# Will this change to a Trainium2 kernel pass its check?

The kernel runs 3 model parts in a row (gptneo, yuan, nllbd) on the 8 cores of one Trainium2 chip. It is written with Tile and Bass and kept as a source tree under src/, which a build step joins into one file. The check builds it, runs it in the instruction-level simulator with the race detector on, and compares the outputs with a reference. The source before the change passes.

## The change

~~~diff
--- a/src/common/layout.py
+++ b/src/common/layout.py
@@ -13,21 +13,22 @@
     "hid": (116 * K, 2 * K, "up", "down"),
     "part": (118 * K, 4 * K, "down", "sum0"),
     **{f"w_{n}": (128 * K + 8 * K * i, 8 * K, "load", "qkv") for i, n in enumerate("qkv")},
-    "y0_t": (104 * K, 4 * K, "qkv", "qkv"),
-    "sq_junk": (108 * K, 4 * K, "qkv", "qkv"),
-    "qk_s": (112 * K, 2 * K, "qkv", "rope"),
-    "qk_cos": (114 * K, 2 * K, "qkv", "rope"),
-    "qk_sin": (116 * K, 2 * K, "qkv", "rope"),
-    "qk_rot": (118 * K, 2 * K, "qkv", "rope"),
-    **{f"k_raw{i}": (152 * K + 8 * K * i, 8 * K, "load", "keys1") for i in range(3)},
-    **{f"k_raw{i}": (56 * K - 8 * K * (i - 3), 8 * K, "keys0", "keys2") for i in range(3, 8)},
-    **{f"k_t{i}": (64 * K + 8 * K * i, 8 * K, "keys0" if i < 5 else "keys2", "keys2") for i in range(8)},
+    "y0_t": (112 * K, 4 * K, "qkv", "qkv"),
+    "sq_junk": (116 * K, 4 * K, "qkv", "qkv"),
+    "qk_s": (116 * K, 2 * K, "rope", "rope"),
+    "qk_cos": (118 * K, 2 * K, "rope", "rope"),
+    "qk_sin": (120 * K, 2 * K, "rope", "rope"),
+    "qk_rot": (122 * K, 2 * K, "rope", "rope"),
+    **{f"k_raw{i}": (152 * K + 8 * K * i, 8 * K, "load", "keys0") for i in range(3)},
+    **{f"k_raw{i}": (56 * K - 8 * K * (i - 3), 8 * K, "keys0", "keys1") for i in (3, 4)},
+    **{f"k_raw{i}": (152 * K + 8 * K * (i - 5), 8 * K, "sum0", "keys2") for i in (5, 6, 7)},
+    **{f"k_t{i}": (64 * K + 8 * K * i, 8 * K, "keys0" if i < 5 else "keys1" if i < 6 else "keys2", "keys2") for i in range(8)},
     "s_t": (112 * K, 1 * K, "probs", "probs"),
     "p": (113 * K, 1 * K, "probs", "probs"),
-    "spread": (160 * K, 4 * K, "keys2", "probs"),
-    "p_blk": (164 * K, 4 * K, "probs", "values"),
-    "zeros": (159 * K, 1 * K, "keys2", "final"),
-    **{f"v_raw{i}": (8 * K * i, 8 * K, "qkv" if i < 3 else "probs", "values") for i in range(8)},
+    "spread": (148 * K, 4 * K, "rope", "probs"),
+    "p_blk": (118 * K, 4 * K, "probs", "values"),
+    "zeros": (205 * K + 512, 1 * K, "load", "final"),
+    **{f"v_raw{i}": (8 * K * i, 8 * K, "qkv", "values") for i in range(8)},
     "w_o": (128 * K, 8 * K, "keys2", "sum1"),
     "mix_t": (125 * K + 512, 512, "values", "part"),
     "yo_part0": (32 * K, 2 * K, "part", "sum1"),
@@ -41,7 +42,7 @@
     "mem_t": (118 * K, 6 * K, "memory", "ln2"),
     "kc_t": (124 * K, 768, "cross", "cross"),
     "vc": (124 * K + 768, 768, "cross", "crossmix"),
-    "rows3": (152 * K, 6 * K, "keys2", "final"),
+    "rows3": (152 * K, 6 * K, "probs", "final"),
     "xn3": (0, 2 * K, "self", "mlp"),
     "h3": (2 * K, 2 * K, "self", "mlp"),
     "q3_t": (4 * K, 256, "self", "cross"),
@@ -57,14 +58,14 @@
     "res_b": (16 * K, 2 * K, "mlp", "mlp"),
     "x_blk": (203 * K, 512, "load", "sum0"),
     "y0_blk": (203 * K + 512, 512, "sum0", "qkv"),
-    "y0_own": (203 * K, 512, "qkv", "selfmix"),
+    "y0_own": (203 * K, 512, "qkv", "crossmix"),
     "y1_blk0": (204 * K, 256, "sum1", "sum1"),
-    "y1_blk1": (204 * K + 256, 256, "sum1", "self"),
-    "v_new": (205 * K + 512, 1 * K, "qkv", "probs"),
-    "q_bf": (123 * K, 512, "qkv", "rope"),
+    "y1_blk1": (204 * K + 256, 256, "sum1", "crossmix"),
+    "v_new": (206 * K + 512, 1 * K, "qkv", "probs"),
+    "q_bf": (124 * K, 512, "rope", "rope"),
     "q_t": (204 * K + 512, 512, "qkv", "keys2"),
-    "pv_new": (124 * K, 512, "probs", "values"),
-    "dot_junk": (123 * K + 512, 512, "qkv", "rope"),
+    "pv_new": (122 * K, 512, "probs", "values"),
+    "dot_junk": (124 * K + 512, 512, "rope", "rope"),
     "stat": (205 * K, 256, "load", "final"),
     "rx_gptneo_parts": (176 * K, 4 * K, "load", "final"),
     "rx_gptneo_y": (180 * K, 4 * K, "load", "final"),
@@ -92,8 +93,8 @@
     "vec_rows1": (122 * K + 512, 256, "load", "load"),
     "gains_b": (122 * K + 768, 96, "load", "load"),
     "trig_b": (123 * K, 256, "load", "load"),
-    "vec_rows3": (158 * K, 256, "keys2", "probs"),
-    "gains3_b": (158 * K + 256, 96, "keys2", "probs"),
+    "vec_rows3": (158 * K, 256, "probs", "probs"),
+    "gains3_b": (158 * K + 256, 96, "probs", "probs"),
 }
 BANKS = {
     "vec_t1": (2, 1, "load", "load"),
@@ -136,28 +137,28 @@
     "s3_1": (0, 1, "selfmix", "selfmix"),
     "p3_t": (1, 1, "selfmix", "selfmix"),
     "mix3": (2, 1, "selfmix", "selfmix"),
-    "y1b": (3, 1, "selfmix", "selfmix"),
+    "y1b": (4, 1, "crossmix", "crossmix"),
     "c_t0": (0, 1, "cross", "cross"),
     "c_t1": (1, 1, "cross", "cross"),
     "cq": (3, 1, "cross", "cross"),
     "cs_0": (0, 1, "crossmix", "crossmix"),
-    "cs_1": (4, 1, "cross", "crossmix"),
+    "cs_1": (1, 1, "crossmix", "crossmix"),
     "cp_t": (5, 1, "crossmix", "crossmix"),
     "cmix": (3, 1, "crossmix", "crossmix"),
-    "m_t0": (1, 1, "mlp", "mlp"),
+    "m_t0": (0, 1, "mlp", "mlp"),
     "m_t1": (2, 1, "mlp", "mlp"),
     "hid3_0": (3, 1, "mlp", "mlp"),
     "hid3_1": (4, 1, "mlp", "mlp"),
     "part3_0": (5, 1, "mlp", "mlp"),
-    "part3_1": (0, 1, "mlp", "mlp"),
+    "part3_1": (1, 1, "mlp", "mlp"),
     "blk3": (1, 1, "final", "final"),
+    "warm_qkv": (1, 1, "keys1", "keys1"),
     "warm_v": (1, 1, "values", "values"),
     "warm_part": (1, 1, "part", "part"),
     "warm_ln1": (5, 1, "ln1", "ln1"),
     "warm_soft": (4, 1, "selfmix", "selfmix"),
     "warm_mix": (5, 1, "selfmix", "selfmix"),
     "warm_csoft": (2, 1, "crossmix", "crossmix"),
-    "warm_cmix": (1, 1, "crossmix", "crossmix"),
     "warm_ln3": (3, 1, "ln3", "ln3"),
     "warm_last": (2, 1, "final", "final"),
 }
--- a/src/nllbd/weights.py
+++ b/src/nllbd/weights.py
@@ -22,13 +22,12 @@
     _attention(env, "w_q", "w_k", "w_v")
 def second(env, arrived):
     env.stream.hold(arrived)
-    env.w_o3 = _full(env, "w_o", "w_o3")
     env.mem = env.sbuf("mem", [P, RT, D])
     env.stream.load(env.mem, env.ins["nllbd_mem"][:, :].rearrange("(r p) d -> p r d", p=P))
-    _attention(env, "w_cq")
+    env.w_o3 = _full(env, "w_o", "w_o3")
+    _attention(env, "w_ck", "w_cv", "w_cq")
 def third(env, arrived):
     env.stream.hold(arrived)
-    _attention(env, "w_ck", "w_cv")
     env.w_co3 = _full(env, "w_co", "w_co3")
     env.w_up3 = env.sbuf("w_up3", [P, KT, HID])
     env.stream.load(env.w_up3, _rows(env, "w_up"))
--- a/src/schedule.py
+++ b/src/schedule.py
@@ -15,39 +15,37 @@
         qkv.loads(env)
         consts.own_columns(env, k)
         consts.build(env, k)
+        prepare(env, k)
         h = prologue.norm(env, k)
         k.vecs1.finish(k)
         consts.trig(env, k)
         hid = up.run(env, k, h)
         part = down.run(env, hid)
-        for c in range(3, 8):
+        for c in (3, 4):
             cache.load(c)
         parts = combine.send(env, xch, part)
         for c in range(3):
             cache.turn(c)
+        for c in (5, 6, 7):
+            cache.load(c)
         y0 = combine.total(env, k, xch, parts)
-        cache.turn(3)
+        for c in (3, 4, 5):
+            cache.turn(c)
+        for c in range(6):
+            vals.load(c)
+        warm(env, k, "warm_qkv", 8)
         q = qkv.run(env, k, y0)
-        for c in range(3):
-            vals.load(c)
         outproj.own_columns(env, y0)
         probs.prepare(env, k)
-        prepare(env, k)
-        cache.turn(4)
+        outproj.loads(env)
+        for c in (6, 7):
+            vals.load(c)
+            cache.turn(c)
+        env.stream.store(env.outs[0][:, :], y0[:].rearrange("p r f -> p (r f)"))
+        s_t = scores.begin(env)
+        for c in range(8):
+            scores.chunk(env, q, cache, s_t, c)
         nllbd_weights.small(env, k)
-        s_t = scores.begin(env)
-        for c in range(4):
-            scores.chunk(env, q, cache, s_t, c)
-        for c in range(5, 8):
-            cache.turn(c)
-            scores.chunk(env, q, cache, s_t, c - 1)
-        scores.chunk(env, q, cache, s_t, 7)
-        for c in range(3, 6):
-            vals.load(c)
-        outproj.loads(env)
-        for c in range(6, 8):
-            vals.load(c)
-        env.stream.store(env.outs[0][:, :], y0[:].rearrange("p r f -> p (r f)"))
         p = probs.run(env, k, q, s_t)
         k.gains3.finish()
         k.vecs3.finish(k)
@@ -55,25 +53,25 @@
         mix = vals.run(p)
         sent0 = outproj.partial(env, xch, mix, 0)
         part1 = outproj.partial_sums(env, mix, 1)
-        warm(env, k, "warm_part", 8)
+        warm(env, k, "warm_part", 12)
         y1 = outproj.total(env, k, xch, sent0, 0)
         sent1 = outproj.send(xch, part1, 1)
         nllbd_weights.second(env, y1)
-        warm(env, k, "warm_ln1", 26)
+        warm(env, k, "warm_ln1", 22)
         res, heads = selfattn.run(env, k, xch, y1)
         mem = memory.turn(env, k)
+        warm(env, k, "warm_mix", 6)
         nllbd_weights.third(env, heads)
-        y1b = outproj.total(env, k, xch, sent1, 1)
-        warm(env, k, "warm_mix", 4)
         selfattn.finish(env, k, res, heads)
         memory.keys_values(env, k, mem)
         heads = cross.run(env, k, xch, res, mem)
+        y1b = outproj.total(env, k, xch, sent1, 1)
         for i, y in enumerate((y1, y1b)):
             env.stream.store(env.outs[1][:, i * 1024 : (i + 1) * 1024], y[:].rearrange("p r f -> p (r f)"))
-        warm(env, k, "warm_cmix", 10)
+        warm(env, k, "warm_csoft", 12)
         cross.finish(env, k, res, heads)
         warm(env, k, "warm_ln3", 9)
         part = mlp.run(env, k, res)
-        warm(env, k, "warm_last", 10)
+        warm(env, k, "warm_last", 13)
         final.run(env, k, xch, part)
 
--- a/src/yuan/values.py
+++ b/src/yuan/values.py
@@ -25,7 +25,7 @@
                         mix[:, i, :, :].rearrange("p a h -> p (a h)"), self.raw[c][:, i % CHUNK, u, :],
                         p.blk[:, u, i, :], start=False, stop=u == U - 1, skip_group_check=True,
                     )
-            if c > 2:
+            if 2 < c < CHUNKS - 1:
                 warm(self.env, self.k, "warm_v", 5)
         mix_t = self.env.sbuf("mix_t", [P, HEADS, P])
         nc.vector.tensor_copy(out=mix_t[:], in_=by_head)
~~~

## Review

The diff moves many SBUF offsets and phases in src/common/layout.py, such as y0_t, sq_junk, k_raw, spread, zeros and v_new. This look reads the first part of that table, from its head, to find out what the phase names mean, in which order they run, and which other tiles lie on the bytes that the moved tiles take.

~~~text
$ cat -n src/common/layout.py | sed -n '1,80p'
1	K = 1024
2	STAGES = (
3	    "load", "norm", "up", "down", "keys0", "sum0", "keys1", "qkv", "rope", "keys2", "probs", "values", "part", "sum1",
4	    "ln1", "self", "selfmix", "memory", "ln2", "cross", "crossmix", "ln3", "mlp", "final",
5	)
6	BUFFERS = {
7	    **{f"g_up{i}": (8 * K * i, 8 * K, "load", "up") for i in range(4)},
8	    **{f"g_down{i}": (32 * K + 8 * K * i, 8 * K, "load", "down") for i in range(4)},
9	    "x0": (104 * K, 2 * K, "load", "norm"),
10	    "x1": (106 * K, 2 * K, "load", "norm"),
11	    "xn": (108 * K, 4 * K, "norm", "norm"),
12	    "h": (112 * K, 4 * K, "norm", "up"),
13	    "hid": (116 * K, 2 * K, "up", "down"),
14	    "part": (118 * K, 4 * K, "down", "sum0"),
15	    **{f"w_{n}": (128 * K + 8 * K * i, 8 * K, "load", "qkv") for i, n in enumerate("qkv")},
16	    "y0_t": (104 * K, 4 * K, "qkv", "qkv"),
17	    "sq_junk": (108 * K, 4 * K, "qkv", "qkv"),
18	    "qk_s": (112 * K, 2 * K, "qkv", "rope"),
19	    "qk_cos": (114 * K, 2 * K, "qkv", "rope"),
20	    "qk_sin": (116 * K, 2 * K, "qkv", "rope"),
21	    "qk_rot": (118 * K, 2 * K, "qkv", "rope"),
22	    **{f"k_raw{i}": (152 * K + 8 * K * i, 8 * K, "load", "keys1") for i in range(3)},
23	    **{f"k_raw{i}": (56 * K - 8 * K * (i - 3), 8 * K, "keys0", "keys2") for i in range(3, 8)},
24	    **{f"k_t{i}": (64 * K + 8 * K * i, 8 * K, "keys0" if i < 5 else "keys2", "keys2") for i in range(8)},
25	    "s_t": (112 * K, 1 * K, "probs", "probs"),
26	    "p": (113 * K, 1 * K, "probs", "probs"),
27	    "spread": (160 * K, 4 * K, "keys2", "probs"),
28	    "p_blk": (164 * K, 4 * K, "probs", "values"),
29	    "zeros": (159 * K, 1 * K, "keys2", "final"),
30	    **{f"v_raw{i}": (8 * K * i, 8 * K, "qkv" if i < 3 else "probs", "values") for i in range(8)},
31	    "w_o": (128 * K, 8 * K, "keys2", "sum1"),
32	    "mix_t": (125 * K + 512, 512, "values", "part"),
33	    "yo_part0": (32 * K, 2 * K, "part", "sum1"),
34	    "yo_part1": (34 * K, 2 * K, "part", "sum1"),
35	    "w_o3": (64 * K, 16 * K, "part", "selfmix"),
36	    "w_co3": (80 * K, 16 * K, "part", "crossmix"),
37	    "w_up3": (96 * K, 8 * K, "part", "mlp"),
38	    "w_down3": (104 * K, 8 * K, "part", "mlp"),
39	    **{f"w_att3_{i}": (136 * K + 2 * K * i, 2 * K, "values", "cross") for i in range(6)},
40	    "mem": (112 * K, 6 * K, "sum1", "memory"),
41	    "mem_t": (118 * K, 6 * K, "memory", "ln2"),
42	    "kc_t": (124 * K, 768, "cross", "cross"),
43	    "vc": (124 * K + 768, 768, "cross", "crossmix"),
44	    "rows3": (152 * K, 6 * K, "keys2", "final"),
45	    "xn3": (0, 2 * K, "self", "mlp"),
46	    "h3": (2 * K, 2 * K, "self", "mlp"),
47	    "q3_t": (4 * K, 256, "self", "cross"),
48	    "k3_t": (4 * K + 256, 256, "self", "self"),
49	    "v3": (4 * K + 512, 256, "self", "selfmix"),
50	    "mix3": (4 * K + 768, 256, "selfmix", "crossmix"),
51	    "p3": (5 * K, 3 * K, "self", "crossmix"),
52	    "pn3": (8 * K, 1536, "self", "crossmix"),
53	    "pt3": (10 * K, 1536, "selfmix", "crossmix"),
54	    "hid3": (12 * K, 1 * K, "mlp", "mlp"),
55	    "part3": (13 * K, 2 * K, "mlp", "final"),
56	    "blk3": (15 * K, 256, "final", "final"),
57	    "res_b": (16 * K, 2 * K, "mlp", "mlp"),
58	    "x_blk": (203 * K, 512, "load", "sum0"),
59	    "y0_blk": (203 * K + 512, 512, "sum0", "qkv"),
60	    "y0_own": (203 * K, 512, "qkv", "selfmix"),
61	    "y1_blk0": (204 * K, 256, "sum1", "sum1"),
62	    "y1_blk1": (204 * K + 256, 256, "sum1", "self"),
63	    "v_new": (205 * K + 512, 1 * K, "qkv", "probs"),
64	    "q_bf": (123 * K, 512, "qkv", "rope"),
65	    "q_t": (204 * K + 512, 512, "qkv", "keys2"),
66	    "pv_new": (124 * K, 512, "probs", "values"),
67	    "dot_junk": (123 * K + 512, 512, "qkv", "rope"),
68	    "stat": (205 * K, 256, "load", "final"),
69	    "rx_gptneo_parts": (176 * K, 4 * K, "load", "final"),
70	    "rx_gptneo_y": (180 * K, 4 * K, "load", "final"),
71	    "rx_yuan_parts0": (184 * K, 2 * K, "load", "final"),
72	    "rx_yuan_y0": (186 * K, 2 * K, "load", "final"),
73	    "rx_yuan_parts1": (188 * K, 2 * K, "load", "final"),
74	    "rx_yuan_y1": (190 * K, 2 * K, "load", "final"),
75	    "rx_nllbd_self": (192 * K, 2 * K, "load", "final"),
76	    "rx_nllbd_cross": (194 * K, 2 * K, "load", "final"),
77	    "rx_nllbd_parts": (196 * K, 2 * K, "load", "final"),
78	    "rx_nllbd_y": (198 * K, 2 * K, "load", "final"),
79	    "ident": (200 * K, 256, "load", "final"),
80	    "ident_f": (200 * K + 256, 512, "load", "final"),
~~~

The lines gave the order of the phases and the old table to line 80: spread moves to 148K, the tail of w_v at 144K to 152K, and v_new would end at 207K + 512. This look reads on from line 80 to find out whether other tiles lie on those bytes, which limit the table has, and which phases share the banks that the diff moves.

~~~text
$ cat -n src/common/layout.py | sed -n '81,160p'
81	    "ident_8": (200 * K + 768, 256, "load", "final"),
82	    "ones": (201 * K, 256, "load", "final"),
83	    "ones_8": (201 * K + 256, 256, "load", "final"),
84	    "causal": (201 * K + 512, 256, "load", "final"),
85	    "place": (201 * K + 768, 32, "load", "probs"),
86	    "vecs1": (201 * K + 800, 32, "load", "up"),
87	    "vecs3": (201 * K + 832, 64, "load", "final"),
88	    "gains": (202 * K, 192, "load", "final"),
89	    "gains3": (202 * K + 192, 192, "load", "final"),
90	    "trig": (202 * K + 384, 512, "load", "rope"),
91	    "row_down": (122 * K, 512, "load", "sum0"),
92	    "vec_rows1": (122 * K + 512, 256, "load", "load"),
93	    "gains_b": (122 * K + 768, 96, "load", "load"),
94	    "trig_b": (123 * K, 256, "load", "load"),
95	    "vec_rows3": (158 * K, 256, "keys2", "probs"),
96	    "gains3_b": (158 * K + 256, 96, "keys2", "probs"),
97	}
98	BANKS = {
99	    "vec_t1": (2, 1, "load", "load"),
100	    "trig_t": (3, 1, "load", "load"),
101	    "vec_t3": (4, 1, "probs", "probs"),
102	    "x_t0": (0, 1, "norm", "norm"),
103	    "x_t1": (1, 1, "norm", "norm"),
104	    "up0": (2, 1, "up", "up"),
105	    "up1": (3, 1, "up", "up"),
106	    **{f"down{i}": (4 + i, 1, "down", "down") for i in range(4)},
107	    **{f"k_t{i}": (4 + i, 1, "keys0", "keys2") for i in range(4)},
108	    "y0": (0, 1, "sum0", "sum0"),
109	    "h_t0": (0, 1, "qkv", "qkv"),
110	    "h_t1": (1, 1, "qkv", "qkv"),
111	    "qk": (2, 1, "qkv", "qkv"),
112	    "v": (3, 1, "qkv", "qkv"),
113	    "q_t": (0, 1, "rope", "rope"),
114	    "s_t": (0, 1, "keys2", "probs"),
115	    "s": (1, 1, "probs", "probs"),
116	    **{f"p_t{i}": ((2, 5, 6, 7)[i], 1, "probs", "probs") for i in range(4)},
117	    "mix": (3, 1, "values", "part"),
118	    "yo0": (4, 1, "part", "part"),
119	    "yo1": (5, 1, "part", "part"),
120	    "yo2": (6, 1, "part", "part"),
121	    "yo3": (7, 1, "part", "part"),
122	    "mem_t0": (0, 1, "memory", "memory"),
123	    "mem_t1": (1, 1, "memory", "memory"),
124	    "mem_t2": (4, 1, "memory", "memory"),
125	    "kc": (5, 1, "ln2", "cross"),
126	    "vc": (2, 1, "ln2", "cross"),
127	    "y1": (3, 1, "sum1", "sum1"),
128	    "res0": (6, 1, "self", "mlp"),
129	    "res1": (7, 1, "self", "mlp"),
130	    "x3_t0": (0, 1, "self", "self"),
131	    "x3_t1": (1, 1, "self", "self"),
132	    "q3": (2, 1, "self", "self"),
133	    "k3": (3, 1, "self", "self"),
134	    "v3": (4, 1, "self", "self"),
135	    "s3_0": (5, 1, "self", "self"),
136	    "s3_1": (0, 1, "selfmix", "selfmix"),
137	    "p3_t": (1, 1, "selfmix", "selfmix"),
138	    "mix3": (2, 1, "selfmix", "selfmix"),
139	    "y1b": (3, 1, "selfmix", "selfmix"),
140	    "c_t0": (0, 1, "cross", "cross"),
141	    "c_t1": (1, 1, "cross", "cross"),
142	    "cq": (3, 1, "cross", "cross"),
143	    "cs_0": (0, 1, "crossmix", "crossmix"),
144	    "cs_1": (4, 1, "cross", "crossmix"),
145	    "cp_t": (5, 1, "crossmix", "crossmix"),
146	    "cmix": (3, 1, "crossmix", "crossmix"),
147	    "m_t0": (1, 1, "mlp", "mlp"),
148	    "m_t1": (2, 1, "mlp", "mlp"),
149	    "hid3_0": (3, 1, "mlp", "mlp"),
150	    "hid3_1": (4, 1, "mlp", "mlp"),
151	    "part3_0": (5, 1, "mlp", "mlp"),
152	    "part3_1": (0, 1, "mlp", "mlp"),
153	    "blk3": (1, 1, "final", "final"),
154	    "warm_v": (1, 1, "values", "values"),
155	    "warm_part": (1, 1, "part", "part"),
156	    "warm_ln1": (5, 1, "ln1", "ln1"),
157	    "warm_soft": (4, 1, "selfmix", "selfmix"),
158	    "warm_mix": (5, 1, "selfmix", "selfmix"),
159	    "warm_csoft": (2, 1, "crossmix", "crossmix"),
160	    "warm_cmix": (1, 1, "crossmix", "crossmix"),
~~~

The table's phases say when bytes are claimed, though the lines read so far do not show what enforces them. From the buffer names and the env.sbuf call in the diff, this look greps src for the allocators and for the names BUFFERS, BANKS and STAGES, to find out where the placement is used and what orders a new tile after an old one.

~~~text
$ grep -rnE 'BUFFERS|BANKS|STAGES|def sbuf|def psum|def warm|def bank|tile_critical|semaphore\(|\.release\(|class Env|def hold|def load\(|def store\(' src
src/nllbd/memory.py:27:def store(env, k, mem):
src/common/warm.py:6:def warm(env, k, bank, n):
src/common/arena.py:1:from src.common.layout import BANKS, BUFFERS, STAGES
src/common/arena.py:5:    order = {s: i for i, s in enumerate(STAGES)}
src/common/arena.py:6:    rows = [("sbuf", n, *r) for n, r in BUFFERS.items()] + [("psum", n, *r) for n, r in BANKS.items()]
src/common/arena.py:18:    def sbuf(self, name, shape, dtype):
src/common/arena.py:19:        at, size = BUFFERS[name][:2]
src/common/arena.py:25:    def psum(self, name, shape, dtype):
src/common/arena.py:26:        bank = BANKS[name][0]
src/common/stream.py:6:        self.sems = [tc.alloc_semaphore(f"stream{i}") for i in range(RING)]
src/common/stream.py:9:    def load(self, tile, src, dst=None, longest=None):
src/common/stream.py:12:        with self.tc.tile_critical(name=f"load{self.count}", done={(sem, 16): [tile[:]]}):
src/common/stream.py:16:    def hold(self, tile):
src/common/stream.py:19:        sem = self.tc.alloc_semaphore(f"small{self.groups}")
src/common/stream.py:21:        with self.tc.tile_critical(name=f"small{self.groups}", done={(sem, 16 * len(pairs)): [tile[:]]}):
src/common/stream.py:24:    def store(self, dst, src):
src/common/layout.py:2:STAGES = (
src/common/layout.py:6:BUFFERS = {
src/common/layout.py:98:BANKS = {
src/common/env.py:12:class Env:
src/common/env.py:22:    def sbuf(self, name, shape, dtype=BF16):
src/common/env.py:24:    def psum(self, name, shape, dtype=F32):
src/common/exchange.py:2:BUFFERS = {
src/common/exchange.py:20:        self.rx = {n: self.env.sbuf("rx_" + n, s, BF16) for n, s in BUFFERS.items()}
src/build.py:158:def load(name):
src/yuan/values.py:10:    def load(self, c):
src/yuan/keys.py:12:    def load(self, c):
~~~

The table lists no other tile above v_new's new end; the limit was not shown. The grep put its readers in src/common/arena.py at lines 1 to 26, so this look reads that file, to find out whether an overlap in bytes or banks is refused by the table check, and what makes the writer of a new tile wait for the readers of the old one.

~~~text
$ cat -n src/common/arena.py | sed -n '1,60p'
1	from src.common.layout import BANKS, BUFFERS, STAGES
2	BANK = 2048
3	SIZE = {"float32": 4, "bfloat16": 2}
4	def check():
5	    order = {s: i for i, s in enumerate(STAGES)}
6	    rows = [("sbuf", n, *r) for n, r in BUFFERS.items()] + [("psum", n, *r) for n, r in BANKS.items()]
7	    for i, (kind, name, at, size, first, last) in enumerate(rows):
8	        assert order[first] <= order[last], name
9	        for kind2, name2, at2, size2, first2, last2 in rows[:i]:
10	            bytes_meet = kind == kind2 and at < at2 + size2 and at2 < at + size
11	            lives_meet = order[first] <= order[last2] and order[first2] <= order[last]
12	            assert not (bytes_meet and lives_meet), f"{name} and {name2} share {kind} bytes while both live"
13	class Arena:
14	    def __init__(self, tc, stack):
15	        check()
16	        self._sbuf = stack.enter_context(tc.sbuf_pool(name="arena", bufs=1))
17	        self._psum = stack.enter_context(tc.psum_pool(name="banks", bufs=1))
18	    def sbuf(self, name, shape, dtype):
19	        at, size = BUFFERS[name][:2]
20	        need = SIZE[dtype.name] if hasattr(dtype, "name") else 4
21	        for n in shape[1:]:
22	            need *= n
23	        assert need <= size, f"{name} needs {need} bytes, the plan has {size}"
24	        return self._sbuf.tile(list(shape), dtype, name=name, tag=name, offset=at)
25	    def psum(self, name, shape, dtype):
26	        bank = BANKS[name][0]
27	        return self._psum.tile(list(shape), dtype, name=name, tag=name, offset=bank * BANK)
~~~

The same grep pointed to src/common/stream.py, lines 6 to 24, where RING stream semaphores are allocated and load, hold and store are defined. The diff reorders loads, so this look reads that file, to find out how the ring is counted, on which queue the loads go, and what happens when two loads share one semaphore.

~~~text
$ cat -n src/common/stream.py | sed -n '1,50p'
1	RING = 10
2	LONGEST = 1024
3	class Stream:
4	    def __init__(self, tc):
5	        self.tc, self.nc = tc, tc.nc
6	        self.sems = [tc.alloc_semaphore(f"stream{i}") for i in range(RING)]
7	        self.count = 0
8	        self.groups = 0
9	    def load(self, tile, src, dst=None, longest=None):
10	        sem = self.sems[self.count % RING]
11	        self.count += 1
12	        with self.tc.tile_critical(name=f"load{self.count}", done={(sem, 16): [tile[:]]}):
13	            self.nc.sync.dma_start(
14	                out=tile[:] if dst is None else dst, in_=src, max_dma_last_dim=longest
15	            ).then_inc(sem, 16)
16	    def hold(self, tile):
17	        self.nc.sync.keepalive_nop([self.nc.sync.lower_ap(tile[:])])
18	    def group(self, tile, pairs, engine):
19	        sem = self.tc.alloc_semaphore(f"small{self.groups}")
20	        self.groups += 1
21	        with self.tc.tile_critical(name=f"small{self.groups}", done={(sem, 16 * len(pairs)): [tile[:]]}):
22	            for dst, src in pairs:
23	                engine.dma_start(out=dst, in_=src).then_inc(sem, 16)
24	    def store(self, dst, src):
25	        return self.nc.sync.dma_start(out=dst, in_=src)
~~~

The table check in arena.py line 12 asserts only on the listed lives, and stream.py lines 6 to 15 give load number n the semaphore n modulo 10. Since the diff reorders some of those loads, this look greps src/yuan for each stream call and dma_start, to find out which loads lie ten apart.

~~~text
$ grep -rnE 'stream\.|dma_start|^def |_full\(|_attention\(|_rows\(' src/yuan
src/yuan/probs.py:7:def prepare(env, k):
src/yuan/probs.py:15:def run(env, k, q, s_t):
src/yuan/values.py:13:        self.env.stream.load(raw, self.src[:, c * CHUNK : (c + 1) * CHUNK, :], raw[:].rearrange("p i u e -> p i (u e)"))
src/yuan/outproj.py:6:def loads(env):
src/yuan/outproj.py:8:    env.stream.load(env.w_o, env.ins["yuan_w_o"][:, :].rearrange("(h p) n -> p h n", p=P))
src/yuan/outproj.py:9:def partial_sums(env, mix, half):
src/yuan/outproj.py:19:def own_columns(env, y0):
src/yuan/outproj.py:26:def send(xch, part, half):
src/yuan/outproj.py:28:def partial(env, xch, mix, half):
src/yuan/outproj.py:30:def total(env, k, xch, parts, half):
src/yuan/scores.py:3:def begin(env):
src/yuan/scores.py:5:def chunk(env, q, keys, s_t, c):
src/yuan/qkv.py:8:def loads(env):
src/yuan/qkv.py:12:        env.stream.load(w, env.ins["yuan_w_" + n][:, :].rearrange("(p j) n -> p j n", p=P), longest=LONGEST)
src/yuan/qkv.py:14:def run(env, k, y0):
src/yuan/qkv.py:51:def _turn(env, k, s):
src/yuan/keys.py:5:def groups_of(cache):
src/yuan/keys.py:14:        self.env.stream.load(raw, self.src[:, c * CHUNK : (c + 1) * CHUNK, :], raw[:].rearrange("p i u e -> p i (u e)"))
~~~

The order in which the loads, turns and score chunks are issued is set in src/schedule.py, of which the diff shows hunks alone. This look reads the whole file before the change, to find out what stands before line 15, in which place each object is made, and which calls between the hunks use sbuf tiles or the stream.

~~~text
$ cat -n src/schedule.py | sed -n '1,80p'
1	from src.common import consts, exchange
2	from src.common.warm import prepare, warm
3	from src.gptneo import combine, down, prologue, up
4	from src.nllbd import cross, final, memory, mlp, selfattn
5	from src.nllbd import weights as nllbd_weights
6	from src.yuan import keys, outproj, probs, qkv, scores, values
7	def run(env):
8	    with env.tc.manual_schedule(), exchange.Exchange(env) as xch:
9	        k = consts.loads(env)
10	        cache = keys.Keys(env, k)
11	        vals = values.Values(env, k)
12	        prologue.loads(env)
13	        for c in range(3):
14	            cache.load(c)
15	        qkv.loads(env)
16	        consts.own_columns(env, k)
17	        consts.build(env, k)
18	        h = prologue.norm(env, k)
19	        k.vecs1.finish(k)
20	        consts.trig(env, k)
21	        hid = up.run(env, k, h)
22	        part = down.run(env, hid)
23	        for c in range(3, 8):
24	            cache.load(c)
25	        parts = combine.send(env, xch, part)
26	        for c in range(3):
27	            cache.turn(c)
28	        y0 = combine.total(env, k, xch, parts)
29	        cache.turn(3)
30	        q = qkv.run(env, k, y0)
31	        for c in range(3):
32	            vals.load(c)
33	        outproj.own_columns(env, y0)
34	        probs.prepare(env, k)
35	        prepare(env, k)
36	        cache.turn(4)
37	        nllbd_weights.small(env, k)
38	        s_t = scores.begin(env)
39	        for c in range(4):
40	            scores.chunk(env, q, cache, s_t, c)
41	        for c in range(5, 8):
42	            cache.turn(c)
43	            scores.chunk(env, q, cache, s_t, c - 1)
44	        scores.chunk(env, q, cache, s_t, 7)
45	        for c in range(3, 6):
46	            vals.load(c)
47	        outproj.loads(env)
48	        for c in range(6, 8):
49	            vals.load(c)
50	        env.stream.store(env.outs[0][:, :], y0[:].rearrange("p r f -> p (r f)"))
51	        p = probs.run(env, k, q, s_t)
52	        k.gains3.finish()
53	        k.vecs3.finish(k)
54	        nllbd_weights.first(env)
55	        mix = vals.run(p)
56	        sent0 = outproj.partial(env, xch, mix, 0)
57	        part1 = outproj.partial_sums(env, mix, 1)
58	        warm(env, k, "warm_part", 8)
59	        y1 = outproj.total(env, k, xch, sent0, 0)
60	        sent1 = outproj.send(xch, part1, 1)
61	        nllbd_weights.second(env, y1)
62	        warm(env, k, "warm_ln1", 26)
63	        res, heads = selfattn.run(env, k, xch, y1)
64	        mem = memory.turn(env, k)
65	        nllbd_weights.third(env, heads)
66	        y1b = outproj.total(env, k, xch, sent1, 1)
67	        warm(env, k, "warm_mix", 4)
68	        selfattn.finish(env, k, res, heads)
69	        memory.keys_values(env, k, mem)
70	        heads = cross.run(env, k, xch, res, mem)
71	        for i, y in enumerate((y1, y1b)):
72	            env.stream.store(env.outs[1][:, i * 1024 : (i + 1) * 1024], y[:].rearrange("p r f -> p (r f)"))
73	        warm(env, k, "warm_cmix", 10)
74	        cross.finish(env, k, res, heads)
75	        warm(env, k, "warm_ln3", 9)
76	        part = mlp.run(env, k, res)
77	        warm(env, k, "warm_last", 10)
78	        final.run(env, k, xch, part)
~~~

The listings show that k_raw loads 5 to 7, v_raw loads 0 to 5 and w_o change place near qkv.run, and that manual_schedule is in force; the nllbd and prologue loads were not listed. From the diff's y0_t, sq_junk, qk_s and q_bf, this look reads src/yuan/qkv.py, to find out when each is made, written and last read.

~~~text
$ cat -n src/yuan/qkv.py | sed -n '1,75p'
1	from src.common.env import ACT, ALU, BF16, F32, P
2	from src.common.norm import rms_scale
3	from src.common.stream import LONGEST
4	from src.common.turn import turn_columns
5	from src.yuan.config import D, EPS, HEADS, KT, SCALE
6	class Query:
7	    pass
8	def loads(env):
9	    env.w_qkv = []
10	    for n in "qkv":
11	        w = env.sbuf("w_" + n, [P, KT, 256])
12	        env.stream.load(w, env.ins["yuan_w_" + n][:, :].rearrange("(p j) n -> p j n", p=P), longest=LONGEST)
13	        env.w_qkv.append(w)
14	def run(env, k, y0):
15	    nc = env.nc
16	    flat = y0[:].rearrange("p r f -> p (r f)")
17	    junk = env.sbuf("sq_junk", [P, D])
18	    rstd, rstd_q = rms_scale(env, k.stat, junk[:], flat, D, EPS, SCALE)
19	    h = env.sbuf("y0_t", [P, KT, P])
20	    turn_columns(env, k, h, flat, ("h_t0", "h_t1"), k.gains["yuan_g_a"])
21	    qk, v = env.psum("qk", [P, 512]), env.psum("v", [P, 256])
22	    for j in range(KT):
23	        for acc, w in zip((qk[:, 0:256], qk[:, 256:512], v[:]), env.w_qkv):
24	            first = j == 0 and w is not env.w_qkv[1]
25	            nc.tensor.matmul(acc, h[:, j, :], w[:, j, :], start=first, stop=j == KT - 1, skip_group_check=True)
26	    out = Query()
27	    s = env.sbuf("qk_s", [P, 4, 2, 64], F32)
28	    s_flat = s[:].rearrange("p h c e -> p (h c e)")
29	    nc.scalar.activation(out=s_flat[:, 0:256], in_=qk[:, 0:256], func=ACT.Copy, scale=rstd_q)
30	    nc.scalar.activation(out=s_flat[:, 256:512], in_=qk[:, 256:512], func=ACT.Copy, scale=rstd)
31	    out.v = env.sbuf("v_new", [P, HEADS, P], F32)
32	    nc.vector.tensor_scalar(
33	        out=out.v[:].rearrange("p h e -> p (h e)"), in0=v[:], scalar1=rstd, scalar2=None, op0=ALU.mult
34	    )
35	    rot = _turn(env, k, s)
36	    q = env.sbuf("q_bf", [P, HEADS, P])
37	    nc.vector.tensor_copy(out=q[:], in_=rot[:, 0:2, :])
38	    turned = env.psum("q_t", [P, HEADS, P], BF16)
39	    for head in range(HEADS):
40	        nc.tensor.transpose(turned[:, head, :], q[:, head, :], k.ident[:])
41	    out.q_t = env.sbuf("q_t", [P, HEADS, P])
42	    nc.vector.tensor_copy(out=out.q_t[:], in_=turned[:])
43	    out.s_new = k.stat[:, 32:34]
44	    dots = env.sbuf("dot_junk", [P, P], F32)
45	    for head in range(HEADS):
46	        nc.vector.tensor_tensor_reduce(
47	            out=dots[:], in0=rot[:, head, :], in1=rot[:, 2 + head, :], scale=1.0, scalar=0.0, op0=ALU.mult, op1=ALU.add,
48	            accum_out=k.stat[:, 32 + head : 33 + head],
49	        )
50	    return out
51	def _turn(env, k, s):
52	    nc = env.nc
53	    cos, sin = env.sbuf("qk_cos", [P, 4, 2, 64], F32), env.sbuf("qk_sin", [P, 4, 2, 64], F32)
54	    for i, t in enumerate((cos, sin)):
55	        trig = k.trig[:, i, :].unsqueeze(1).to_broadcast([P, 8, 64])
56	        nc.vector.tensor_tensor(
57	            out=t[:].rearrange("p h c e -> p (h c) e"), in0=s[:].rearrange("p h c e -> p (h c) e"), in1=trig, op=ALU.mult
58	        )
59	    rot = env.sbuf("qk_rot", [P, 4, P], F32)
60	    nc.vector.tensor_tensor(out=rot[:, :, 0:64], in0=cos[:, :, 0, :], in1=sin[:, :, 1, :], op=ALU.subtract)
61	    nc.vector.tensor_tensor(out=rot[:, :, 64:128], in0=cos[:, :, 1, :], in1=sin[:, :, 0, :], op=ALU.add)
62	    return rot
~~~

In qkv.py, sq_junk is made at line 17, y0_t at 19, qk_s after the matmuls at 27, and q_bf and dot_junk still later, so the program order agrees with the new phases. The diff turns keys 3 to 5 before qkv.run and 6 and 7 after v_raw loads; this look reads src/yuan/keys.py to find out how load and turn take tiles and engines.

~~~text
$ cat -n src/yuan/keys.py | sed -n '1,50p'
1	from src.common.env import BF16, P
2	from src.common.turn import copy
3	from src.yuan.config import CHUNK, CHUNKS, E, G, SUB, U
4	ENGINES = (0, 1, 0, 0, 1, 0, 1, 0)
5	def groups_of(cache):
6	    return cache[:, :, :, :].rearrange("b k s e -> (b k s e)").rearrange("(i p x) -> p i x", p=P, x=U * E)
7	class Keys:
8	    def __init__(self, env, k):
9	        self.env, self.k = env, k
10	        self.src = groups_of(env.ins["yuan_k_past"])
11	        self.raw, self.k_t = {}, []
12	    def load(self, c):
13	        raw = self.raw[c] = self.env.sbuf(f"k_raw{c}", [P, CHUNK, U, E])
14	        self.env.stream.load(raw, self.src[:, c * CHUNK : (c + 1) * CHUNK, :], raw[:].rearrange("p i u e -> p i (u e)"))
15	    def turn(self, c):
16	        nc, raw = self.env.nc, self.raw[c]
17	        self.k_t.append(self.env.sbuf(f"k_t{c}", [P, CHUNK, G, P]))
18	        for i in range(CHUNK):
19	            turn = c * CHUNK + i
20	            bank = self.env.psum(f"k_t{turn % 4}", [P, G, U, SUB], BF16)
21	            for u in range(U):
22	                nc.tensor.transpose(bank[:, :, u, :], raw[:, i, u, :], self.k.ident[:])
23	            copy(self.env, ENGINES[turn % 8], self.k_t[c][:, i, :, :], bank[:].rearrange("p g u s -> p g (u s)"))
~~~

In keys.py, lines 17 to 23 take k_t by its number and psum banks 4 to 7 by turn modulo 4, the same wherever the turns stand, as long as they run in ascending order, since line 17 appends to self.k_t. The diff moves the second outproj.total behind cross.run and puts sq_junk on bytes of part. This look reads src/common/exchange.py to find out which semaphores each exchange counts and what holds a sent tile.

~~~text
$ cat -n src/common/exchange.py | sed -n '1,80p'
1	from src.common.env import BF16, CORES, P
2	BUFFERS = {
3	    "gptneo_parts": [P, CORES, 2 * P],
4	    "gptneo_y": [P, CORES, 2 * P],
5	    "yuan_parts0": [P, CORES, P],
6	    "yuan_y0": [P, CORES, P],
7	    "yuan_parts1": [P, CORES, P],
8	    "yuan_y1": [P, CORES, P],
9	    "nllbd_self": [P, CORES, P],
10	    "nllbd_cross": [P, CORES, P],
11	    "nllbd_parts": [P, CORES, P],
12	    "nllbd_y": [P, CORES, P],
13	}
14	GATHER = "R p f -> S p R f"
15	SCATTER = "R p (S f) -> S p R f"
16	class Exchange:
17	    def __init__(self, env):
18	        self.env = env
19	    def __enter__(self):
20	        self.rx = {n: self.env.sbuf("rx_" + n, s, BF16) for n, s in BUFFERS.items()}
21	        self.cm = self.env.tc.collective(
22	            replica_groups=[list(range(CORES))], shared_outs=[t[:] for t in self.rx.values()], sems=len(self.rx)
23	        )
24	        self.cc = self.cm.__enter__()
25	        self.sem = dict(zip(self.rx, self.cc.sems))
26	        return self
27	    def __exit__(self, *exc):
28	        return self.cm.__exit__(*exc)
29	    def _send(self, name, src, **how):
30	        dst = self.rx[name]
31	        inc = self.cc.remote_dma_broadcast_einops(dst[:], src, remote_sem=self.sem[name], **how)
32	        self.cc.wait_inc(self.sem[name], inc, acquire=[dst[:]])
33	        return dst
34	    def gather(self, name, src):
35	        return self._send(name, src, repeat=GATHER)
36	    def scatter(self, name, src):
37	        return self._send(name, src, rearrange=SCATTER)
~~~

Each exchange in exchange.py has its own rx tile and semaphore, lines 20 to 32, so no count is shared when the second total moves. The diff moves cs_1 from bank 4 to bank 1, which c_t1 also holds, and puts y1b and warm_csoft between cross.run and cross.finish; this look reads src/nllbd/cross.py to find out where each bank is taken and last read.

~~~text
$ cat -n src/nllbd/cross.py | sed -n '1,70p'
1	from src.common.warm import warm
2	from src.nllbd import attend, memory
3	def run(env, k, xch, res, mem):
4	    h = attend.normed(env, k, [r[:] for r in res], ("c_t0", "c_t1"), "nllbd_g_c", "nllbd_b_c")
5	    q = attend.project_t(env, "cq", env.w_att[3], h)
6	    q_t = attend.queries(env, k, q, "nllbd_b_cq")
7	    memory.store(env, k, mem)
8	    s = attend.scores(env, k, ("cs_0", "cs_1"), q_t, mem.k_t)
9	    warm(env, k, "warm_csoft", 6)
10	    p_t = attend.probabilities(env, k, s, "cp_t")
11	    mixed = attend.mix(env, k, "cmix", p_t, mem.v, "nllbd_b_cv")
12	    return xch.gather("nllbd_cross", mixed[:])
13	def finish(env, k, res, heads):
14	    attend.add_output(env, k, res, heads, env.w_co3, k.rows3[:, 1, :])
~~~

In cross.py, c_t1 is named at line 4 before the cs banks at line 8; warm_csoft is used at line 9. Line 5 takes the query weights as env.w_att[3], while the diff loads w_ck and w_cv before w_cq. This look reads src/nllbd/weights.py to find out whether _attention places a weight by name or by loading order.

~~~text
$ cat -n src/nllbd/weights.py | sed -n '1,50p'
1	from src.common.consts import Gains, Vectors
2	from src.common.env import P
3	from src.nllbd.config import ATT, D, GAINS, HID, KT, MT, RT, VECS
4	def _rows(env, name):
5	    return env.ins["nllbd_" + name][:, :].rearrange("(p j) n -> p j n", p=P)
6	def _attention(env, *names):
7	    for name in names:
8	        i = ATT.index(name)
9	        env.stream.load(env.w_att[i], _rows(env, name))
10	def _full(env, name, tile):
11	    t = env.sbuf(tile, [P, KT, D])
12	    env.stream.load(t, env.ins["nllbd_" + name][:, :].rearrange("(r p) n -> p r n", p=P))
13	    return t
14	def small(env, k):
15	    sync, row = env.nc.sync, lambda name: env.ins["nllbd_" + name][:].rearrange("(o n) -> o n", o=1)
16	    k.gains3 = Gains(env, "gains3", [("nllbd_" + n, KT) for n in GAINS], sync)
17	    k.vecs3 = Vectors(env, "vecs3", [("nllbd_" + n, width) for n, width in VECS], sync)
18	    k.rows3 = env.sbuf("rows3", [1, 3, D])
19	    env.stream.group(k.rows3, [(k.rows3[:, i, :], row(n)) for i, n in enumerate(("b_o", "b_co", "b_down"))], sync)
20	def first(env):
21	    env.w_att = [env.sbuf(f"w_att3_{i}", [P, KT, P]) for i in range(len(ATT))]
22	    _attention(env, "w_q", "w_k", "w_v")
23	def second(env, arrived):
24	    env.stream.hold(arrived)
25	    env.w_o3 = _full(env, "w_o", "w_o3")
26	    env.mem = env.sbuf("mem", [P, RT, D])
27	    env.stream.load(env.mem, env.ins["nllbd_mem"][:, :].rearrange("(r p) d -> p r d", p=P))
28	    _attention(env, "w_cq")
29	def third(env, arrived):
30	    env.stream.hold(arrived)
31	    _attention(env, "w_ck", "w_cv")
32	    env.w_co3 = _full(env, "w_co", "w_co3")
33	    env.w_up3 = env.sbuf("w_up3", [P, KT, HID])
34	    env.stream.load(env.w_up3, _rows(env, "w_up"))
35	    env.w_down3 = env.sbuf("w_down3", [P, MT, D])
36	    env.stream.load(env.w_down3, env.ins["nllbd_w_down"][:, :].rearrange("(m p) n -> p m n", p=P))
~~~

The answer from weights.py is that line 8 finds the slot by name with ATT.index, so loading w_cq last leaves env.w_att[3] of cross.py line 5 unchanged. No overlap of lives was found in the table. Still open are the SBUF limit, the reuse of ring semaphores, and Tile's waits on overlapping tiles, whose code was not read. Does the changed kernel pass?

## Verdict

1. The change moves SBUF tiles and banks, turns keys 3 to 5 before qkv.run, and issues v_raw, w_o and the second total at other places.
2. Bytes: k_t5 now fills 104K to 112K from keys1. y0_t moves to 112K and sq_junk to 116K; k_t6 and k_t7 begin at keys2. In qkv.py sq_junk (line 17) precedes qk_s (line 27), so the shared 116K follows program order. k_raw5 to 7 follow the turns of k_raw0 to 2; v_raw6 follows turn 4.
3. sq_junk meets part at 118K. Remote y0 likely arrives only after part was received; exchange.py lines 31 and 32 name a separate semaphore for each exchange.
4. Banks: c_t1 is named at cross.py line 4, before cs_1 at line 8. y1b takes bank 4, which cs_1 left.
5. Weights: weights.py line 8 indexes by name, so the new loading order keeps every slot that cross.py uses.
6. Queue: each moved load waits for work earlier in program order, so no cycle was found.
7. Open: stream.py line 10 reuses ten semaphores, and v_raw3 to 5 lose the late gate of the key turns. The sequence of loads before the nllbd weights is unchanged; Tile likely orders reuse. The SBUF limit, against v_new's end at 207K + 512, and Tile's overlap waits were also unread. The ring weighs most; likely no failure.

Forecast: passes.

## The check

~~~text
tile_stack_gptneo_yuan_nllbd.py: 33 modules, 1136 lines
Relative error of output 0 in the simulator: 2.730e-03
Relative error of output 1 in the simulator: 4.047e-03
Relative error of output 2 in the simulator: 6.748e-03
1 passed
~~~

## What the pass rests on

The check passed with relative errors near 0.003 to 0.007, which leaves open why. The order that turns keys 6 and 7 after qkv.run keeps k_t6 at 112K off y0_t and sq_junk. From the tile call in arena.py line 24, this look greps lib for offset and slot handling: what happens when a tile is made over bytes of one still to be read?

~~~text
$ grep -rnE 'waiting for tile slot|waiting for slot|[Dd]eadlock|overlapping tile|offset: *(int|Optional)|manual_schedule' lib/concourse
(library or docs, not printed)
~~~

The hits pointed to the deadlock path in tile_scheduler.py, lines 119 to 146, where slot waits join the text, and to the offset argument in tile_rust.pyi line 128; the lines shown do not say when a slot is given back. This look greps tile_rust.pyi for overlap, release, last use and slot, to find out when a tile over another's bytes may start.

~~~text
$ grep -rnE 'overlap|[Rr]elease[sd]?\b.*(slot|tile|read|use)|at a fixed|last use|slot' lib/concourse/tile_rust.pyi
(library or docs, not printed)
~~~

Beside that question on slots, the earlier grep of lib/concourse pointed to manual_schedule in tile_rust.pyi at line 667. Since src/schedule.py line 8 enters it, this look reads from there, to find out whether instructions keep the order of the program on each engine, so that a waiting tile made before its blocker's last reader holds up that reader.

~~~text
$ cat -n lib/concourse/tile_rust.pyi | sed -n '660,700p'
(library or docs, not printed)
~~~

The stub lines 667 to 700 did not state how manual_schedule orders an engine, and the slot grep showed no rule for giving a slot back, so both stay unread. From the scores.chunk calls in the diff, this look reads src/yuan/scores.py, to find out whether the reader of k_t6 also needs the query of qkv.run, which would close a circle.

~~~text
$ cat -n src/yuan/scores.py | sed -n '1,30p'
1	from src.common.env import P
2	from src.yuan.config import CHUNK, G, HEADS, SEQS
3	def begin(env):
4	    return env.psum("s_t", [P, HEADS, P])
5	def chunk(env, q, keys, s_t, c):
6	    for i in range(CHUNK):
7	        for g in range(G):
8	            b, head = SEQS * (c * CHUNK + i) + g // HEADS, g % HEADS
9	            env.nc.tensor.matmul(
10	                s_t[:, head, b : b + 1], keys.k_t[c][:, i, g, :], q.q_t[:, head, b : b + 1], start=True, stop=True
11	            )
~~~

The answer from scores.py is yes: the matmul at lines 9 to 11 reads keys.k_t[c] and q.q_t together, and q_t is made late in qkv.run. This run moves turn 6 alone before qkv.run and keeps its load, offsets and phases, so the table check sees no difference. Does Tile then refuse the circle of waits?

The order that leaves cache.turn(6) behind qkv.run guards 112K to 120K, where k_t6 meets y0_t and sq_junk. With turn 6 ahead, k_t6 holds those bytes until score chunk 6, whose matmul needs q.q_t from qkv.run. qkv.run first makes sq_junk at 116K and y0_t at 112K, which should wait for k_t6 to be given up. Each then waits on the other, so the scheduler should likely stop at the build with a deadlock on a tile slot. The phases in layout.py are unchanged, so the arena check should accept them.

~~~diff
--- a/src/schedule.py
+++ b/src/schedule.py
@@ -29,7 +29,7 @@
         for c in (5, 6, 7):
             cache.load(c)
         y0 = combine.total(env, k, xch, parts)
-        for c in (3, 4, 5):
+        for c in (3, 4, 5, 6):
             cache.turn(c)
         for c in range(6):
             vals.load(c)
@@ -40,7 +40,8 @@
         outproj.loads(env)
         for c in (6, 7):
             vals.load(c)
-            cache.turn(c)
+            if c == 7:
+                cache.turn(c)
         env.stream.store(env.outs[0][:, :], y0[:].rearrange("p r f -> p (r f)"))
         s_t = scores.begin(env)
         for c in range(8):
~~~

Deadlock at the build: the scheduler reports that sq_junk waits for a tile slot held by k_t6, whose score matmuls stand behind it; no core runs and no outputs are compared.

~~~text
tile_stack_gptneo_yuan_nllbd.py: 33 modules, 1137 lines
E   concourse.bass_interp.DeadlockException: Deadlock detected!
E   Tile w_o_978 (needed by I-2395, InstRemoteWaitInc from src/common/stream.py:12) is waiting for a slot of tag 'w_o' (without tag= or offset=, a tile's tag is its name) of pool 'arena' (bufs=1); live tiles on the bytes of that tag's free slots: w_q_205.
E   Tile sq_junk_857 (needed by I-858, InstActivation from src/common/norm.py:30) is waiting for a slot of tag 'sq_junk' (without tag= or offset=, a tile's tag is its name) of pool 'arena' (bufs=1); live tiles on the bytes of that tag's free slots: k_t6_777.
E   If tiles on the same bytes must be live at the same time, give one of them other bytes, for example with offset= or a larger ring window.
Core 0 deadlocked waiting for tile slot w_o_978 (space=SB, bytes=1048576, tag=Some("w_o_arena_95")) in I-2395
Core 0 deadlocked waiting for tile slot sq_junk_857 (space=SB, bytes=524288, tag=Some("sq_junk_arena_95")) in I-858
(cores stuck: [0]; every core's waits and its program are in check.log)
1 failed
~~~

## Why

In the changed src/schedule.py, cache.turn runs for keys 3 to 5 before qkv.run, and for 6 and 7 after it. In src/common/layout.py, y0_t and sq_junk leave the bytes of k_t5 for those of k_t6, at 112K to 120K. The changed kernel passed. With turn 6 alone put ahead of qkv.run, the build ended in a deadlock: sq_junk waited for bytes on which k_t6 was live, while k_t6's matmul in src/yuan/scores.py needs q_t, which qkv.run makes after sq_junk. That run bears out the place of turn 6; the runs do not isolate the moved banks, the v_raw loads, the reuse of stream semaphores or the second outproj.total.

What held was qkv.run making its temporaries before any k_t tile on the same bytes; what failed was k_t6 made first, while its reader needed qkv.run's result.

Read before the verdict: src/common/layout.py:1-80, src/common/layout.py:81-160, src/common/arena.py:1-60, src/common/stream.py:1-50, src/schedule.py:1-80, src/yuan/qkv.py:1-75, src/yuan/keys.py:1-50, src/common/exchange.py:1-80, src/nllbd/cross.py:1-70, src/nllbd/weights.py:1-50.
